# Will this change to a Trainium2 kernel pass its check?

The kernel runs 3 model parts in a row (falcon3, mt5d, qwen306) on the 8 cores of one Trainium2 chip. It is written with Tile and Bass and kept as a source tree under src/, which a build step joins into one file. The check builds it, runs it in the instruction-level simulator with the race detector on, and compares the outputs with a reference. The source before the change passes.

## The change

~~~diff
--- a/src/falcon3/reduce.py
+++ b/src/falcon3/reduce.py
@@ -1,14 +1,19 @@
 from src.common.arena import BF16
 from src.common.products import added
 from src.falcon3.config import MT5, OUT
-def add_up(k, i, bank):
+def add_up(k, bank):
     p, b = k.f, k.bank[bank]
-    x1 = p.x1_own[:].rearrange("p r (m n) -> p (r m) n", m=2)
-    if i == 0:
-        k.V.wait(added(k, b[:, 0:144], lambda s: p.part_in[0][:, s, :], x1[:, 0:MT5, 0:24]))
-        return k.V.up(k.dve.tensor_copy(k.m.y0[:], b[:, 0:144].rearrange("p (i n) -> p i n", n=24)))
-    added(k, b[:, 0:320], lambda s: p.part_in[1][:, s, 0:320], x1[:, MT5:OUT, :])
-    k.V.wait(added(k, b[:, 320:368], lambda s: p.part_in[1][:, s, 320:368], x1[:, 0:MT5, 24:32], first=False))
+    k.V.wait(added(k, b[:, 0:144], lambda s: p.part_in[0][:, s, :], x1(k)[:, 0:MT5, 0:24]))
+    return k.V.up(k.dve.tensor_copy(k.m.y0[:], b[:, 0:144].rearrange("p (i n) -> p i n", n=24)))
+def x1(k):
+    return k.f.x1_own[:].rearrange("p r (m n) -> p (r m) n", m=2)
+def sums(k, bank):
+    p, b = k.f, k.bank[bank]
+    added(k, b[:, 0:320], lambda s: p.part_in[1][:, s, 0:320], x1(k)[:, MT5:OUT, :])
+    return added(k, b[:, 320:368], lambda s: p.part_in[1][:, s, 320:368], x1(k)[:, 0:MT5, 24:32], first=False)
+def take(k, bank, full):
+    p, b = k.f, k.bank[bank]
+    k.V.wait(full)
     k.dve.tensor_copy(p.y0T[:, MT5:OUT, :], b[:, 0:320].rearrange("p (i n) -> p i n", n=32))
     return k.V.up(k.dve.tensor_copy(p.y0T[:, 0:MT5, 24:32], b[:, 320:368].rearrange("p (i n) -> p i n", n=8)))
 def copy(k):
--- a/src/mt5d/attention.py
+++ b/src/mt5d/attention.py
@@ -70,5 +70,5 @@
     k.V.wait(k.A.up(k.act.activation(inv, inv, ACT.Exp, scale=-1.0)), full)
     p.mix_in = k.V.up(k.dve.tensor_tensor(p.mix[:, lo:lo + n], mix, inv, ALU.mult))
 def send(k):
-    k.x.gather(k.m.mix_all[:], k.m.mix[:], "R p f -> S p R f")
+    return k.x.gather(k.m.mix_all[:], k.m.mix[:], "R p f -> S p R f", late=True)
 
--- a/src/mt5d/cross.py
+++ b/src/mt5d/cross.py
@@ -52,12 +52,14 @@
         for bank, lo, hi in ((g, 0, 512), (3 + g, 512, 640)):
             mm = k.pe.matmul(k.bank[bank][row:row + n, 0:hi - lo], p.qk[half, 0, token:token + n], p.ck[half, lo:hi], start=True, stop=True)
     return k.P.up(mm)
-def maxima(k, g, full, factor):
+def reduced(k, g, full):
+    p = k.m
+    k.V.wait(full)
+    k.dve.reduce_max(p.small[:, g:g + 1], k.bank[g][:], X)
+    return k.V.up(k.dve.reduce_max(p.small[:, 3 + g:4 + g], k.bank[3 + g][:, 0:128], X))
+def shifted(k, g, last, factor):
     p = k.m
     m, m2, r, minus = (p.small[:, i:i + 1] for i in (g, 3 + g, R + g // 2, MINUS + g // 2))
-    k.V.wait(full)
-    k.dve.reduce_max(m, k.bank[g][:], X)
-    last = k.V.up(k.dve.reduce_max(m2, k.bank[3 + g][:, 0:128], X))
     if g != 1:
         k.V.wait(factor)
         last = k.V.up(k.dve.tensor_scalar(minus, r, -1.0, None, ALU.mult))
@@ -90,29 +92,31 @@
     sq.append(squares(k, 2, h_in[2]))
     k.A.wait(q_in)
     q_in = k.A.up(k.act.activation(p.qk[:, 0, 0:128], k.bank[6][:, 0:128], ACT.Copy, scale=SCALE))
-    factor = norms.rsqrt(k, p.small[:, R:R + 1], k.bank[5][:, 0:1], DIM, sums(k, 0, k.bank[5], sq))
-    h_in.append(stream(k, 3, full))
+    full = sums(k, 0, k.bank[5], sq), full
+    h_in.append(stream(k, 3, full[1]))
+    factor = norms.rsqrt(k, p.small[:, R:R + 1], k.bank[5][:, 0:1], DIM, full[0])
     late = squares(k, 3, h_in[3])
+    kept.append(keep(k, 3, h_in[3]))
     k.P.wait(q_in, *kept[:2])
-    ready = [maxima(k, 0, scores(k, 0), factor)]
-    kept.append(keep(k, 3, h_in[3]))
-    second = scores(k, 1)
-    memory.values(k, 6, 0, 2)
+    full = [scores(k, 0), scores(k, 1)]
     k.P.wait(kept[3])
     q_in = k.P.up(q(k, 1, k.bank[7], range(6)))
-    ready.append(maxima(k, 1, second, factor))
+    last = [reduced(k, 0, full[0])]
     k.V.wait(q_in)
     q_in = k.V.up(k.dve.tensor_scalar(p.qk[:, 0, 128:192], k.bank[7][:, 0:64], SCALE, None, ALU.mult))
+    ready = [shifted(k, 0, last[0], factor)]
+    ready.append(shifted(k, 1, reduced(k, 1, full[1]), factor))
     read, factor = norms.power(k, p.small[:, R + 1:R + 2], k.bank[5][:, 0:1], DIM, sums(k, 1, k.bank[5], [late, factor]))
-    values = memory.values(k, 6, 2, 4, 256)
     k.P.wait(q_in, read, kept[2])
-    ready.append(maxima(k, 2, scores(k, 2), factor))
-    memory.take_values(k, 6, 0, 4, values, k.V, k.dve.tensor_copy)
+    ready.append(shifted(k, 2, reduced(k, 2, scores(k, 2)), factor))
+    values = memory.values(k, 6, 0, 4)
     own(k, kept)
     done = [exps(k, g, ready[g]) for g in range(3)]
     turn = lambda g: attention.turned(k, p.cp[g], p.cpT[g], [(g, 0, k.V, k.dve.tensor_copy)] + [(3 + g, 2, k.A, k.act.copy)] * (g == 2), done[g])
     weigh = lambda g: attention.weighed(k, g, p.cv, p.cpT[g], 640, turns[g])
-    turns = [turn(0), turn(1)]
+    turns = [turn(0)]
+    memory.take_values(k, 6, 0, 4, values, k.V, k.dve.tensor_copy)
+    turns.append(turn(1))
     k.P.wait(*p.cv_in)
     weighs = [weigh(0)]
     turns.append(turn(2))
--- a/src/schedule.py
+++ b/src/schedule.py
@@ -75,21 +75,19 @@
         down.product(k, (6,))
     with Section(k):
         tables(k, LN_EXP)
-        p.norm.square(p.y0[:], reduce.add_up(k, 0, 4))
+        p.norm.square(p.y0[:], reduce.add_up(k, 4))
         down.product(k, (8,), by_dve=True)
     qkv.send(k, p.y0)
     with Section(k):
         k.w.hold(p.norm.factors(k.bank[5]))
         m_load.cross_attention(k)
-        m_load.head_rows(k, "co")
         down.product(k, (9,))
     qkv.send_factors(k)
     with Section(k):
         down.product(k, (7, 10))
     with Section(k):
         m_attention.run(k)
-    m_attention.send(k)
-    down.send_rest(k, 0, 160)
+    mix = m_attention.send(k)
     with Section(k):
         qkv.gained(k, ("wcq",), "mt5d_g_c")
         cross.residual(k)
@@ -99,9 +97,12 @@
         reduce.copy(k)
         q_attention.zeros(k)
         q_qkv.gains(k)
+    k.x.arrive(mix, block=True)
+    down.send_rest(k, 0, 160)
     with Section(k):
         cross.run(k)
         k.w.hold(p.mix_arrived)
+        m_load.head_rows(k, "co")
         q_load.keys(k, 0, 4)
         m_load.paired(k, "gate", "w_gate")
         m_load.paired(k, "up", "w_up")
@@ -122,6 +123,7 @@
     with Section(k):
         k.w.hold(p.norm.factors(k.bank[6]))
         q_load.front(k, "kv")
+        q_load.values(k, 0, 2)
         tables(k, GELU)
         down.product(k, (14, 15))
     qkv.send_factors(k)
@@ -140,22 +142,21 @@
     with Section(k):
         q_qkv.take_x(k, 4)
         k.w.hold(p.x_arrived)
-        q_load.values(k, 0, 8)
+        q_load.values(k, 2, 8)
         q_load.rest(k)
+        q_load.plain(k, "down", "w_down")
         warm(k, 7, 4)
         q_qkv.run(k, 4, 5, 6, 3)
         warm(k, 7, 5)
         q_attention.scores(k, 4, 5, 6)
-        warm(k, 7, 7)
+        y0 = reduce.sums(k, 1)
         q_attention.turned(k, 4, 5, 6)
         q_attention.mixed(k, 4)
         q_ffn.parts(k, p.wo, p.mix, 2, 2, p.part[0], p.mix_in, p.w_in["wo"])
     q_ffn.send(k, p.sum1, p.part[0])
     with Section(k):
-        k.w.hold_sent(p.part[0])
-        q_load.plain(k, "down", "w_down")
+        reduce.rows(k, (5, 6), reduce.take(k, 1, y0))
         m_reduce.run(k, (3, 4))
-        reduce.rows(k, (5, 6), reduce.add_up(k, 1, 1))
     y0_in = reduce.send(k)
     y1_in = m_reduce.send(k)
     with Section(k):
~~~

## Review

The diff moves send_rest behind a new k.x.arrive(mix, block=True), and moves head_rows, values and plain loads between sections of src/schedule.py. This look asks which sections stand around those moves and in what order they run.

~~~text
$ cat -n src/schedule.py | sed -n '60,139p'
60	        for group in (2, 3):
61	            load.gate_up(k, group)
62	        load.down(k, 0, 4)
63	        k.w.depth = 6
64	        ffn.finish(k, lambda: tables(k, SILU))
65	        down.first(k)
66	        down.product(k, (4, 5))
67	        m_load.self_attention(k, lambda i: load.down(k, 1, 4, ((0,), (1,), (2, 3))[i]))
68	        load.down(k, 2, 4)
69	    down.send(k)
70	def mt5d(k):
71	    p = k.m
72	    with Section(k):
73	        qkv.gained(k, ("wq", "wk", "wv"), "mt5d_g_a")
74	        down.others(k, 6)
75	        down.product(k, (6,))
76	    with Section(k):
77	        tables(k, LN_EXP)
78	        p.norm.square(p.y0[:], reduce.add_up(k, 0, 4))
79	        down.product(k, (8,), by_dve=True)
80	    qkv.send(k, p.y0)
81	    with Section(k):
82	        k.w.hold(p.norm.factors(k.bank[5]))
83	        m_load.cross_attention(k)
84	        m_load.head_rows(k, "co")
85	        down.product(k, (9,))
86	    qkv.send_factors(k)
87	    with Section(k):
88	        down.product(k, (7, 10))
89	    with Section(k):
90	        m_attention.run(k)
91	    m_attention.send(k)
92	    down.send_rest(k, 0, 160)
93	    with Section(k):
94	        qkv.gained(k, ("wcq",), "mt5d_g_c")
95	        cross.residual(k)
96	        memory.turn(k, range(5), (3, 4, 5, 6, 3))
97	        memory.keys(k, (4, 5))
98	        memory.take_values(k, 6, 4, 5, memory.values(k, 6, 4, 5), k.V, k.dve.tensor_copy)
99	        reduce.copy(k)
100	        q_attention.zeros(k)
101	        q_qkv.gains(k)
102	    with Section(k):
103	        cross.run(k)
104	        k.w.hold(p.mix_arrived)
105	        q_load.keys(k, 0, 4)
106	        m_load.paired(k, "gate", "w_gate")
107	        m_load.paired(k, "up", "w_up")
108	        m_load.plain(k, "down", "w_down")
109	        q_load.keys(k, 4, 8)
110	        k.w.hold(p.wo_free)
111	        q_load.front(k, "q")
112	        out.parts(k, "wco", (0, 1, 2, 5))
113	    out.send(k)
114	    with Section(k):
115	        k.turner.run(k, 7, (4, 6, 7))
116	        down.product(k, (11, 12))
117	    with Section(k):
118	        out.take(k, 5, p.x[:])
119	        p.norm.begin(p.x[:], "mt5d_g_m", p.x_in, p.h)
120	        down.product(k, (13,), by_dve=True)
121	    qkv.send(k, p.h)
122	    with Section(k):
123	        k.w.hold(p.norm.factors(k.bank[6]))
124	        q_load.front(k, "kv")
125	        tables(k, GELU)
126	        down.product(k, (14, 15))
127	    qkv.send_factors(k)
128	    with Section(k):
129	        k.turner.run(k, 6, (4, 5, 7))
130	    with Section(k):
131	        m_ffn.run(k)
132	    m_ffn.send_next(k)
133	    out.send(k)
134	def qwen306(k):
135	    p = k.q
136	    with Section(k):
137	        tables(k, LN_EXP)
138	        k.turner.run(k, 3, (4, 5, 6))
139	    down.send_rest(k, 160, 368)
~~~

The diff calls gather with late=True and arrive with block=True on k.x. This look asks where gather, arrive, late and block are defined or used in src/.

~~~text
$ grep -rnE 'def gather|def arrive|late=|block=|\.arrive\(|\.gather\(|mix_arrived' src
src/schedule.py:104:        k.w.hold(p.mix_arrived)
src/qwen306/ffn.py:10:    k.x.gather(dst[:], src[:], "R p f -> S p R f")
src/common/exchange.py:21:        self.arrive(arrival)
src/common/exchange.py:22:    def arrive(self, arrival, block=False):
src/common/exchange.py:25:    def gather(self, dst, src, pattern, late=False):
src/mt5d/cross.py:77:    p.mix_arrived = full[0]
src/mt5d/attention.py:73:    k.x.gather(k.m.mix_all[:], k.m.mix[:], "R p f -> S p R f")
src/mt5d/ffn.py:54:    k.x.gather(k.m.next_in[:], k.m.next[:].rearrange("p i n -> p (i n)"), "R p f -> S p R f")
src/mt5d/qkv.py:11:    k.x.gather(k.m.h_all[:], own[:].rearrange("p i n -> p (i n)"), "R p f -> S p R f")
src/mt5d/qkv.py:13:    k.x.gather(k.m.r_all[:], k.m.r[:], "R p f -> S p R f")
src/falcon3/attention.py:48:    k.x.gather(k.f.mix_all[t][:], k.f.mix[t][:], "R p f -> S p R f")
src/falcon3/wo.py:41:    k.x.gather(k.f.x1_all[t][:], k.f.x1g[t][:], "R p f -> S p R f")
src/falcon3/wo.py:43:    k.x.gather(k.f.ssq_all[:], k.f.ssq[:], "R p f -> S (R p) f")
~~~

The grep places arrive at src/common/exchange.py:22 and gather at line 25, and schedule.py:91-92 shows send_rest directly after the mix gather. This look asks what arrive waits for and what late and block alter.

~~~text
$ cat -n src/common/exchange.py | sed -n '1,60p'
1	from concourse import mybir
2	from concourse.libnrt import ArmIdentity, get_dma_mask_from_physical
3	ARMS = 128
4	def core_of(arm, rank):
5	    first = int(arm) - int(arm) % 8
6	    chip = [ArmIdentity(first + q, n=ARMS) for q in range(8)]
7	    return next(a.pa for a in chip if a.logical % 8 == rank)
8	def route(arm, source, target):
9	    return get_dma_mask_from_physical(core_of(arm, source).phys, core_of(arm, target).phys)
10	class Exchange:
11	    def __init__(self, k, sems, shared):
12	        self.tc = k.tc
13	        self.block = k.tc.collective(replica_groups=[list(range(8))], sems=sems, shared_outs=shared)
14	        self.cc = self.block.__enter__()
15	        self.free = list(self.cc.sems)
16	    def send(self, dst, src, late, **pattern):
17	        sem = self.free.pop(0)
18	        arrival = sem, self.cc.remote_dma_broadcast_einops(dst, src, remote_sem=sem, **pattern), dst
19	        if late:
20	            return arrival
21	        self.arrive(arrival)
22	    def arrive(self, arrival, block=False):
23	        sem, inc, dst = arrival
24	        self.cc.wait_inc(sem, inc, acquire=[dst], block_collective=block)
25	    def gather(self, dst, src, pattern, late=False):
26	        return self.send(dst, src, late, repeat=pattern)
27	    def scatter(self, dst, src, pattern):
28	        self.send(dst, src, False, rearrange=pattern)
29	    def to_first(self, dst, slot, src):
30	        sem = self.free.pop(0)
31	        for arm in self.tc.SwitchCoreId([mybir.EngineType.Pool], n=ARMS):
32	            rank, target = arm.logical % 8, core_of(arm, 0)
33	            self.cc.remote_dma(slot(rank), src, remote_sem=sem, pid=target.pnc, routing_id=target.rid,
34	                               dma_engine_mask=route(arm, rank, 0))
35	        return sem, dst
36	    def first_has(self, *arrivals):
37	        for arm in self.tc.SwitchCoreId([mybir.EngineType.Pool], n=ARMS):
38	            if arm.logical % 8 == 0:
39	                for sem, dst in arrivals:
40	                    self.cc.wait_inc(sem, sum(route(arm, r, 0).bit_count() for r in range(8)), acquire=[dst])
41	    def close(self):
42	        self.block.__exit__(None, None, None)
~~~

The diff reorders score banks, memory.values and the takes inside run of src/mt5d/cross.py. This look asks what each bank and each wait in that file is.

~~~text
$ cat -n src/mt5d/cross.py | sed -n '1,80p'
1	from src.common import norms, softmax
2	from src.common.kernel import ACT, ALU, X, ds
3	from src.mt5d import attention, memory, out
4	from src.mt5d.config import DIM, GROUPS, HALVES, OWN, SCALE
5	PARTS = (((0, 1), 0, 6), ((2, 3), 0, 6), ((4, 5), 0, 6), (tuple(range(6)), 6, 2))
6	BANKS = (0, 1, 2, 7)
7	R, MINUS = 12, 14
8	def part(i):
9	    tiles, core, n = PARTS[i]
10	    return slice(tiles[0], tiles[-1] + 1), slice(24 * core, 24 * core + 24 * n)
11	def residual(k):
12	    for (tiles, core, n), bank in zip(PARTS, BANKS):
13	        for i in tiles:
14	            at = 24 * n * (i - tiles[0])
15	            mm = k.pe.matmul(k.bank[bank][:, at:at + 24 * n].rearrange("p (r n) -> p r n", r=n), k.c.ident[:],
16	                             k.m.h_all[:, core:core + n, 24 * i:24 * i + 24], start=i == tiles[0], stop=False, skip_group_check=True)
17	    k.P.up(mm)
18	def product_of(k, i):
19	    tiles, _, n = PARTS[i]
20	    return k.bank[BANKS[i]][:, 0:24 * n * len(tiles)].rearrange("p (i n) -> p i n", n=24 * n)
21	def stream(k, i, full):
22	    k.A.wait(full)
23	    return k.A.up(k.act.copy(k.m.xh[(slice(None), *part(i))], product_of(k, i)))
24	def keep(k, i, after):
25	    k.V.wait(after)
26	    return k.V.up(k.dve.tensor_copy(k.m.xs[(slice(None), *part(i))], product_of(k, i)))
27	def squares(k, i, h_in):
28	    at = (slice(None), *part(i))
29	    k.A.wait(h_in)
30	    return k.A.up(k.act.activation(k.m.xsq[at], k.m.xh[at], ACT.Square))
31	def own(k, after):
32	    k.G.wait(*after)
33	    k.m.x_in = k.G.up(k.pool.tensor_copy(k.m.x[:], k.m.xs[:, :, ds(k.rank * OWN, OWN)]))
34	def q(k, t, bank, tiles):
35	    p = k.m
36	    lo, n = HALVES[t]
37	    for j in tiles:
38	        mm = k.pe.matmul(bank[:, 0:n], p.wcq[:, j, :], p.xh[:, j, lo:lo + n], start=j == 0, stop=j == 5)
39	    return mm
40	def sums(k, t, bank, after):
41	    p = k.m
42	    lo, n = HALVES[t]
43	    k.P.wait(*after)
44	    for row in range(0, 128, n):
45	        for j in range(6):
46	            mm = k.pe.matmul(bank[row:row + n, 0:1], p.xsq[:, j, lo:lo + n], k.c.ones[:, 0:1], start=j == 0, stop=j == 5)
47	    return k.P.up(mm)
48	def scores(k, g):
49	    p = k.m
50	    for head, token, n, row in GROUPS[g]:
51	        half = slice(64 * head, 64 * head + 64)
52	        for bank, lo, hi in ((g, 0, 512), (3 + g, 512, 640)):
53	            mm = k.pe.matmul(k.bank[bank][row:row + n, 0:hi - lo], p.qk[half, 0, token:token + n], p.ck[half, lo:hi], start=True, stop=True)
54	    return k.P.up(mm)
55	def maxima(k, g, full, factor):
56	    p = k.m
57	    m, m2, r, minus = (p.small[:, i:i + 1] for i in (g, 3 + g, R + g // 2, MINUS + g // 2))
58	    k.V.wait(full)
59	    k.dve.reduce_max(m, k.bank[g][:], X)
60	    last = k.V.up(k.dve.reduce_max(m2, k.bank[3 + g][:, 0:128], X))
61	    if g != 1:
62	        k.V.wait(factor)
63	        last = k.V.up(k.dve.tensor_scalar(minus, r, -1.0, None, ALU.mult))
64	    k.V.wait(last)
65	    return k.V.up(k.dve.scalar_tensor_tensor(m, m, m2, minus, ALU.max, ALU.mult))
66	def exps(k, g, ready):
67	    p = k.m
68	    m, scale = (p.small[:, i:i + 1] for i in (g, R + g // 2))
69	    softmax.exps(k, p.cp[g][:, 0:512], k.bank[g][:], m, scale, ready)
70	    return softmax.exps(k, p.cp[g][:, 512:640], k.bank[3 + g][:, 0:128], m, scale, ready)
71	def run(k):
72	    p = k.m
73	    mix, w = p.mix_all, p.wo
74	    product = lambda i, tiles, n: out.product(k, out.side_by_side(k.bank[BANKS[i]], n, PARTS[i][0][0]), w, mix, tiles, 24 * PARTS[i][1], n, first=False)
75	    k.P.wait(*p.w_in["wo"], *p.w_in["wcq"])
76	    full = [k.P.up(product(u, PARTS[u][0], 144)) for u in range(3)]
77	    p.mix_arrived = full[0]
78	    h_in, kept, sq = [], [], []
79	    for u in range(3):
80	        h_in.append(stream(k, u, full[u]))
~~~

The diff's hunk at cross.py:90 replaces the order of scores, maxima and values. This look asks what the remaining lines of run say and how kept, q_in and factor flow through them.

~~~text
$ cat -n src/mt5d/cross.py | sed -n '80,135p'
80	        h_in.append(stream(k, u, full[u]))
81	        kept.append(keep(k, u, h_in[u]))
82	        if u < 2:
83	            sq.append(squares(k, u, h_in[u]))
84	    k.P.wait(h_in[1])
85	    q(k, 0, k.bank[6], range(4))
86	    product(3, (0, 1, 2), 48)
87	    k.P.wait(h_in[2])
88	    q_in = k.P.up(q(k, 0, k.bank[6], (4, 5)))
89	    p.wo_free = full = k.P.up(product(3, (3, 4, 5), 48))
90	    sq.append(squares(k, 2, h_in[2]))
91	    k.A.wait(q_in)
92	    q_in = k.A.up(k.act.activation(p.qk[:, 0, 0:128], k.bank[6][:, 0:128], ACT.Copy, scale=SCALE))
93	    factor = norms.rsqrt(k, p.small[:, R:R + 1], k.bank[5][:, 0:1], DIM, sums(k, 0, k.bank[5], sq))
94	    h_in.append(stream(k, 3, full))
95	    late = squares(k, 3, h_in[3])
96	    k.P.wait(q_in, *kept[:2])
97	    ready = [maxima(k, 0, scores(k, 0), factor)]
98	    kept.append(keep(k, 3, h_in[3]))
99	    second = scores(k, 1)
100	    memory.values(k, 6, 0, 2)
101	    k.P.wait(kept[3])
102	    q_in = k.P.up(q(k, 1, k.bank[7], range(6)))
103	    ready.append(maxima(k, 1, second, factor))
104	    k.V.wait(q_in)
105	    q_in = k.V.up(k.dve.tensor_scalar(p.qk[:, 0, 128:192], k.bank[7][:, 0:64], SCALE, None, ALU.mult))
106	    read, factor = norms.power(k, p.small[:, R + 1:R + 2], k.bank[5][:, 0:1], DIM, sums(k, 1, k.bank[5], [late, factor]))
107	    values = memory.values(k, 6, 2, 4, 256)
108	    k.P.wait(q_in, read, kept[2])
109	    ready.append(maxima(k, 2, scores(k, 2), factor))
110	    memory.take_values(k, 6, 0, 4, values, k.V, k.dve.tensor_copy)
111	    own(k, kept)
112	    done = [exps(k, g, ready[g]) for g in range(3)]
113	    turn = lambda g: attention.turned(k, p.cp[g], p.cpT[g], [(g, 0, k.V, k.dve.tensor_copy)] + [(3 + g, 2, k.A, k.act.copy)] * (g == 2), done[g])
114	    weigh = lambda g: attention.weighed(k, g, p.cv, p.cpT[g], 640, turns[g])
115	    turns = [turn(0), turn(1)]
116	    k.P.wait(*p.cv_in)
117	    weighs = [weigh(0)]
118	    turns.append(turn(2))
119	    weighs += [weigh(1), weigh(2)]
120	    for t in range(2):
121	        attention.divided(k, t, *weighs[t + 1])
~~~

The diff calls memory.values(k, 6, 0, 4) once where two calls stood, the second with an offset of 256. This look asks which banks and columns values and take_values of src/mt5d/memory.py use.

~~~text
$ cat -n src/mt5d/memory.py | sed -n '1,50p'
1	from src.common.arena import BF16
2	def turn(k, tiles, banks):
3	    p, c, free = k.m, k.c, {}
4	    k.P.wait(*p.w_in["mem"])
5	    for t, bank in zip(tiles, banks):
6	        b = k.bank[bank].bitcast(BF16)
7	        k.P.wait(free.get(bank))
8	        for j in range(6):
9	            full = k.pe.transpose(b[:, 128 * j:128 * j + 128], p.mem[:, t, j::6], c.ident[:])
10	        line, copy = (k.A, k.act.copy) if t % 2 else (k.V, k.dve.tensor_copy)
11	        line.wait(k.P.up(full))
12	        free[bank] = line.up(copy(p.memT[:, :, 128 * t:128 * t + 128], b[:, 0:768].rearrange("p (j n) -> p j n", j=6)))
13	        p.memT_in.append(free[bank])
14	def keys(k, banks):
15	    p = k.m
16	    k.P.wait(*p.memT_in, *p.w_in["wck"])
17	    for bank, lo, hi, line, copy in ((banks[0], 0, 512, k.V, k.dve.tensor_copy), (banks[1], 512, 640, k.A, k.act.copy)):
18	        b = k.bank[bank]
19	        for j in range(6):
20	            mm = k.pe.matmul(b[:, 0:hi - lo], p.wck[:, j, :], p.memT[:, j, lo:hi], start=j == 0, stop=j == 5)
21	        line.wait(k.P.up(mm))
22	        line.up(copy(p.ck[:, lo:hi], b[:, 0:hi - lo]))
23	def values(k, bank, lo, hi, at=0):
24	    p, b = k.m, k.bank[bank]
25	    k.P.wait(*p.memT_in, *p.w_in["wcv"])
26	    for t in range(lo, hi):
27	        c = at + 128 * (t - lo)
28	        for j in range(6):
29	            mm = k.pe.matmul(b[:, c:c + 128], p.memT[:, j, 128 * t:128 * t + 128], p.wcv[:, j, :], start=t == lo and j == 0, stop=j == 5,
30	                             skip_group_check=True)
31	    return k.P.up(mm)
32	def take_values(k, bank, lo, hi, full, line, copy):
33	    p = k.m
34	    line.wait(full)
35	    p.cv_in.append(line.up(copy(p.cv[:, lo:hi, :], k.bank[bank][:, 0:128 * (hi - lo)].rearrange("p (t n) -> p t n", n=128))))
~~~

The hunk at schedule.py:140 moves reduce.sums(k, 1) between scores and turned and moves the down load forward. This look asks what the sections from line 134 on hold and where bank 1 could be used.

~~~text
$ cat -n src/schedule.py | sed -n '134,190p'
134	def qwen306(k):
135	    p = k.q
136	    with Section(k):
137	        tables(k, LN_EXP)
138	        k.turner.run(k, 3, (4, 5, 6))
139	    down.send_rest(k, 160, 368)
140	    with Section(k):
141	        q_qkv.take_x(k, 4)
142	        k.w.hold(p.x_arrived)
143	        q_load.values(k, 0, 8)
144	        q_load.rest(k)
145	        warm(k, 7, 4)
146	        q_qkv.run(k, 4, 5, 6, 3)
147	        warm(k, 7, 5)
148	        q_attention.scores(k, 4, 5, 6)
149	        warm(k, 7, 7)
150	        q_attention.turned(k, 4, 5, 6)
151	        q_attention.mixed(k, 4)
152	        q_ffn.parts(k, p.wo, p.mix, 2, 2, p.part[0], p.mix_in, p.w_in["wo"])
153	    q_ffn.send(k, p.sum1, p.part[0])
154	    with Section(k):
155	        k.w.hold_sent(p.part[0])
156	        q_load.plain(k, "down", "w_down")
157	        m_reduce.run(k, (3, 4))
158	        reduce.rows(k, (5, 6), reduce.add_up(k, 1, 1))
159	    y0_in = reduce.send(k)
160	    y1_in = m_reduce.send(k)
161	    with Section(k):
162	        p.x_in = q_ffn.total(k, p.sum1, 5, p.x, p.x0)
163	        p.norm.begin(p.x[:], "qwen306_g_m", p.x_in, p.h)
164	        warm(k, 7, 3)
165	        factor = p.norm.factors(k.bank[6])
166	        tables(k, SILU)
167	    with Section(k):
168	        hid = q_ffn.hidden(k, factor, 0)
169	    with Section(k):
170	        q_ffn.parts(k, p.down, p.hid, 3, 2, p.part[1], hid, p.w_in["down"])
171	        warm(k, 7, 8)
172	    sum2_in = k.x.to_first(p.sum2[:], lambda r: p.sum2[:, r, :], p.part[1][:])
173	    k.x.first_has(y0_in, sum2_in, y1_in)
174	    k.is_first = k.sp_rank == 0
175	    reduce.store(k)
176	    with Section(k):
177	        y2 = q_ffn.total(k, p.sum2, 3, p.y2T, p.x)
178	        q_ffn.rows(k, y2, (5, 6))
179	    m_reduce.store(k)
180	    q_ffn.store(k)
181	def run(tc, ins, outs):
182	    k = Kernel(tc, ins, outs)
183	    k.c = Consts(k)
184	    k.f, k.m, k.q = plan.Plan(k.arena), m_plan.Plan(k.arena), q_plan.Plan(k.arena)
185	    f, m, q = k.f, k.m, k.q
186	    m.norm = Columns(k, m_config.TILES, m_config.OWN, m_config.DIM, m.sq, m.r)
187	    q.norm = Columns(k, q_config.TILES, q_config.SEQ, q_config.DIM, q.sq, q.r)
188	    k.turner = cache.Turner(k)
189	    into = (*f.mix_all, *f.x1_all, f.ssq_all, f.x1_own, *f.part_in, m.h_all, m.r_all, m.mix_all, m.part_in, m.next_in, q.sum1, q.sum2)
190	    k.x = Exchange(k, 21, [t[:] for t in into] + [t[:, :] for t in (k.y0_all, k.y1_all)])
~~~

Lines 134-180 and cross.py gave the orders. Bank 6 in cross.run is guarded by q_in and cv_in. Open hazards are bank 1 under the early reduce.sums, q values and down loaded earlier over live tiles, sums awaited across Sections, and send_rest's source held longer. From schedule.py:148-151, which banks and waits do qwen306's scores, turned and mixed use?

~~~text
$ cat -n src/qwen306/attention.py | sed -n '1,80p'
1	from src.common import softmax
2	from src.common.arena import BF16
3	from src.common.kernel import ALU, X
4	from src.qwen306.config import SCALE
5	def zeros(k):
6	    p = k.q
7	    k.pool.memset(p.qrow[:], 0.0)
8	    k.pool.memset(p.sum2[:], 0.0)
9	    p.zeroed = k.G.up(k.pool.memset(p.qpad[:], 0.0))
10	def scores(k, A, B, C):
11	    p, c = k.q, k.c
12	    b, n = k.bank[C], k.bank[A]
13	    k.P.wait(p.k_in, p.pad_in, p.v_in)
14	    new = k.P.up(k.pe.matmul(n[:, 0:16], p.qrow[:].rearrange("p j n -> p (j n)"), p.k[:], start=True, stop=True))
15	    for i in range(4):
16	        for j in range(4):
17	            mm = k.pe.matmul(b[32 * j:32 * j + 32, :], p.qpad[:, 4 * j + i, :], p.kT[:, 4 * j + i, :], start=i == 0, stop=i == 3)
18	    full = k.P.up(mm)
19	    k.V.wait(new)
20	    m, m2, r, r2 = (p.small[:, i:i + 1] for i in range(4))
21	    k.V.wait(k.V.up(k.dve.tensor_tensor(p.s2[:], n[:, 0:16], c.pair[:], ALU.add)))
22	    k.dve.reduce_max(m2, p.s2[:], X)
23	    k.V.wait(full)
24	    ready = softmax.shift(k, m, SCALE, k.V.up(k.dve.reduce_max(m, b[:], X)), m2)
25	    softmax.exps(k, p.p[:, 0:512], b[:], m, SCALE, ready, r)
26	    done = softmax.exps(k, p.p[:, 512:528], p.s2[:], m, SCALE, ready, r2)
27	    p.p_in, p.inverse = done, softmax.inverse(k, r, done, r2)
28	def turned(k, A, B, C):
29	    p, c, r = k.q, k.c, k.q.small[:, 2:3]
30	    t = k.bank[B].bitcast(BF16)
31	    k.P.wait(p.p_in)
32	    k.pe.transpose(t[0:16, 512:640], p.p[:, 512:528], c.ident[:])
33	    for i in range(4):
34	        mm = k.pe.transpose(t[:, 128 * i:128 * i + 128], p.p[:, 128 * i:128 * i + 128], c.ident[:])
35	    k.V.wait(k.P.up(mm))
36	    k.dve.tensor_copy(p.pT[0:16, 4, :].rearrange("p (j n) -> p j n", j=4), t[0:16, 512:640].rearrange("p (j n) -> p j n", j=4)[:, :, 0:8])
37	    p.pT_in = k.V.up(k.dve.tensor_copy(p.pT[:, 0:4, :].rearrange("p t (j n) -> p t j n", j=4),
38	                                      t[:, 0:512].rearrange("p (t j n) -> p t j n", t=4, j=4)[:, :, :, 0:8]))
39	    k.P.wait(p.inverse)
40	    s = k.bank[C]
41	    k.A.wait(k.P.up(k.pe.matmul(s[:, 0:32], r.to_broadcast([128, 128]), c.ident_f[:].rearrange("p (j n) -> p j n", j=4)[:, :, 0:8], start=True, stop=True)))
42	    p.inv_in = k.A.up(k.act.copy(p.inv[:], s[:, 0:32]))
43	def mixed(k, A):
44	    p = k.q
45	    k.P.wait(p.pT_in)
46	    o = k.bank[A]
47	    k.pe.matmul(o[:, 0:32], p.v[:], p.pT[0:16, 4, :], start=True, stop=False, skip_group_check=True)
48	    for i in range(16):
49	        k.P.wait(p.w_in["v_past"][i // 2])
50	        for t in range(4):
51	            mm = k.pe.matmul(o[:, 2 * i:2 * i + 2], p.v_past[i // 2][:, i % 2, t, :], p.pT[:, t, 2 * i:2 * i + 2], start=False, stop=t == 3, skip_group_check=True)
52	    k.V.wait(k.P.up(mm), p.inv_in)
53	    order = "p (b g) -> p g b"
54	    p.mix_in = k.V.up(k.dve.tensor_tensor(p.mix[:], o[:, 0:32].rearrange(order, g=2), p.inv[:].rearrange(order, g=2), ALU.mult))
~~~

Attention.py lines 10-54 take banks only from the arguments, 4, 5 and 6, so bank 1 stays apart there. Still open is where the down weights, values, part, part_in and y0T of the diff lie. This look asks which lines place them in the arenas of the three Plan classes named at schedule.py:184.

~~~text
$ grep -rnE '(self|p)\.(part|part_in|down|v_past|wo|y0T|y0_all|kv|co|wco|mix|mix_all|qpad|qrow|sum1|sum2|x1_own|hid|w_down|wd|mem|memT|cp|cpT|kT|gate|up|arena)(,.*)? = |place\(|arena\.(at|take|new|tile|free)|"(v_past|down|co|wco)"[^)]*:' src
src/qwen306/plan.py:7:        self.v_past, self.k_rows = ([B.take(f"q_{n}{h}", [128, 2, 4, 128], BF16, (F_FFN2 + 1, last)) for h in range(8)]
src/qwen306/plan.py:9:        self.kT = a.region("A", 24).take("q_kT", [128, 16, 512], BF16, (M_CO, Q_ATT))
src/qwen306/plan.py:11:        self.gate, self.up = (C.take("q_" + n, [128, 8, 384], BF16, (M_FFN, Q_FFN)) for n in ("gate", "up"))
src/qwen306/plan.py:12:        self.sum1 = a.region("X").take("q_sum1", [128, 8, 128], BF16, (M_CO, Q_OUT))
src/qwen306/plan.py:13:        self.sum2 = a.region("B0", 29.5).take("q_sum2", [128, 8, 128], BF16, (M_CO, Q_OUT))
src/qwen306/plan.py:19:        self.wo = A.take("q_wo", [128, 2, 1024], BF16, late)
src/qwen306/plan.py:20:        self.down = A.take("q_down", [128, 3, 1024], BF16, late)
src/qwen306/plan.py:23:        self.qpad = E.take("q_qpad", [128, 16, 32], BF16, live)
src/qwen306/plan.py:24:        self.qrow = E.take("q_qrow", [128, 4, 32], BF16, live)
src/qwen306/plan.py:40:        self.mix = E.take("q_mix", [128, 2, 16], BF16, live)
src/qwen306/plan.py:41:        self.part = [E.take(f"q_part{i}", [128, 128], BF16, live) for i in range(2)]
src/qwen306/plan.py:44:        self.hid = E.take("q_hid", [128, 3, 16], BF16, live)
src/common/arena.py:19:    def place(self, name, shape, dtype, at, live):
src/common/arena.py:37:        self.arena, self.at, self.end = arena, at, end
src/common/arena.py:39:        t = self.arena.place(name, shape, dtype, self.at, live)
src/common/kernel.py:19:        self.arena = Arena(nc)
src/common/kernel.py:23:        self.y0_all = nc.dram_tensor("y0_all", [256, 2048], BF16)
src/mt5d/plan.py:8:        self.mem = A.take("m_mem", [128, 5, 768], BF16, (F_DOWN, M_CROSS))
src/mt5d/plan.py:9:        self.memT = A.take("m_memT", [128, 6, 640], BF16, (F_DOWN, M_CROSS))
src/mt5d/plan.py:11:        self.wo = A.take("m_wo", [128, 6, 768], BF16, (F_FFN, M_CROSS))
src/mt5d/plan.py:18:        self.wco = D.take("m_wco", [128, 768], BF16, (F_FRONT, M_CO))
src/mt5d/plan.py:22:        self.gate = B.take("m_gate", [128, 6, 256], BF16, (F_FFN2, M_FFN))
src/mt5d/plan.py:23:        self.up = B.take("m_up", [128, 6, 256], BF16, (F_FFN2, M_FFN))
src/mt5d/plan.py:24:        self.down = B.take("m_down", [128, 2, 768], BF16, (F_FFN2, M_FFN))
src/mt5d/plan.py:27:        self.mix_all = B.take("m_mix_all", [128, 8, 192], BF16, (M_SELF, M_CROSS))
src/mt5d/plan.py:28:        self.part_in = B.take("m_part_in", [128, 8, 144], BF16, (M_SELF, Q_ATT))
src/mt5d/plan.py:30:        self.part = B.take("m_part", [128, 8, 6, 24], BF16, (M_SELF, Q_ATT))
src/mt5d/plan.py:32:        self.hid = B.take("m_hid", [128, 2, 192], BF16, (M_FFN, M_FFN))
src/mt5d/plan.py:48:        self.mix = S.take("m_mix", [128, 192], BF16, live)
src/mt5d/plan.py:57:        self.cp = [S.take(f"m_cp{g}", [128, 640], BF16, (M_CROSS, M_CROSS)) for g in range(3)]
src/mt5d/plan.py:58:        self.cpT = [S.take(f"m_cpT{g}", [128, 5, 128], BF16, (M_CROSS, M_CROSS)) for g in range(3)]
src/build.py:20:    return SRC.parent / (module.replace(".", "/") + ".py")
src/build.py:47:        self.prefix = "" if name == "src.main" else name.removeprefix("src.").replace(".", "_") + "__"
src/build.py:181:    def place(name):
src/build.py:186:                place(x)
src/build.py:191:            place(name)
src/build.py:195:        where.append((len(out), name.replace(".", "/") + ".py"))
src/falcon3/plan.py:12:        self.wo = A.take("f_wo", [128, 16, 256], BF16, (F_FRONT, F_WO2))
src/falcon3/plan.py:14:        self.gate, self.up = ([r.take(f"f_{n}{g}", [128, 4, 1024], BF16, (F_FRONT, F_FFN)) for g in range(4)] for r, n in zip(B, ("gate", "up")))
src/falcon3/plan.py:17:        self.down = [C.take(f"f_down{i}", [128, 8, 128 * (DOWN[i + 1] - DOWN[i])], BF16, (F_FFN, M_CO)) for i in range(3)]
(47 lines in all)
~~~

The grep placed q_down and q_wo in a region A with a phase called late (src/qwen306/plan.py:19-20), v_past through B.take at line 7 and q_kT at A 24 until Q_ATT. This look, following line 19, asks which offsets and phases these tiles have.

~~~text
$ cat -n src/qwen306/plan.py | sed -n '1,50p'
1	from src.common.arena import BF16, F32
2	from src.common.stages import F_FFN2, M_CO, M_FFN, Q_ATT, Q_FFN, Q_OUT, Q_QKV
3	class Plan:
4	    def __init__(self, a):
5	        self.w_in = {}
6	        B = a.region("B1")
7	        self.v_past, self.k_rows = ([B.take(f"q_{n}{h}", [128, 2, 4, 128], BF16, (F_FFN2 + 1, last)) for h in range(8)]
8	                                    for n, last in (("v_past", Q_ATT), ("k_rows", Q_QKV)))
9	        self.kT = a.region("A", 24).take("q_kT", [128, 16, 512], BF16, (M_CO, Q_ATT))
10	        C = a.region("C")
11	        self.gate, self.up = (C.take("q_" + n, [128, 8, 384], BF16, (M_FFN, Q_FFN)) for n in ("gate", "up"))
12	        self.sum1 = a.region("X").take("q_sum1", [128, 8, 128], BF16, (M_CO, Q_OUT))
13	        self.sum2 = a.region("B0", 29.5).take("q_sum2", [128, 8, 128], BF16, (M_CO, Q_OUT))
14	        A = a.region("A")
15	        late = (M_CO, Q_OUT)
16	        self.wq = A.take("q_wq", [128, 8, 256], BF16, late)
17	        self.wk = A.take("q_wk", [128, 8, 128], BF16, late)
18	        self.wv = A.take("q_wv", [128, 8, 128], BF16, late)
19	        self.wo = A.take("q_wo", [128, 2, 1024], BF16, late)
20	        self.down = A.take("q_down", [128, 3, 1024], BF16, late)
21	        E = a.region("E", 0, 8)
22	        live = (M_CO, Q_OUT)
23	        self.qpad = E.take("q_qpad", [128, 16, 32], BF16, live)
24	        self.qrow = E.take("q_qrow", [128, 4, 32], BF16, live)
25	        self.x = E.take("q_x", [128, 8, 16], F32, live)
26	        self.x0 = E.take("q_x0", [128, 8, 16], BF16, live)
27	        self.h = E.take("q_h", [128, 8, 16], BF16, live)
28	        self.sq = E.take("q_sq", [128, 8, 16], BF16, live)
29	        self.r = E.take("q_r", [128, 16], F32, live)
30	        self.col = E.take("q_col", [16, 1], F32, live)
31	        self.u, self.usq, self.ur, self.t, self.gain, self.gain_cos = (
32	            E.take("q_" + n, [128, 48], F32, live) for n in ("u", "usq", "ur", "t", "gain", "gain_cos"))
33	        self.inv = E.take("q_inv", [128, 32], F32, live)
34	        self.k = E.take("q_k", [128, 16], BF16, live)
35	        self.v = E.take("q_v", [16, 128], BF16, live)
36	        self.s2 = E.take("q_s2", [128, 16], F32, live)
37	        self.small = E.take("q_small", [128, 8], F32, live)
38	        self.p = E.take("q_p", [128, 528], BF16, live)
39	        self.pT = E.take("q_pT", [128, 5, 32], BF16, live)
40	        self.mix = E.take("q_mix", [128, 2, 16], BF16, live)
41	        self.part = [E.take(f"q_part{i}", [128, 128], BF16, live) for i in range(2)]
42	        self.g = E.take("q_g", [128, 2, 48], F32, live)
43	        self.act = E.take("q_act", [128, 48], F32, live)
44	        self.hid = E.take("q_hid", [128, 3, 16], BF16, live)
45	        S = a.region("S", 13, 5)
46	        self.y2T = S.take("q_y2T", [128, 8, 16], BF16, (Q_FFN, Q_OUT))
47	        self.y2r = S.take("q_y2r", [16, 1024], BF16, (Q_FFN, Q_OUT))
~~~

Plan lines 15-20 hold q_down apart from q_kT at A 24 and q_wo from M_CO to Q_OUT, so its move overlaps none of those tiles. attention.py:49 indexes w_in v_past by i // 2, while the diff splits values into 0-2 and 2-8. Do the loads called at schedule.py:143 append to that list or replace it?

~~~text
$ cat -n src/qwen306/load.py | sed -n '1,60p'
1	def paired(k, name, source):
2	    dst = getattr(k.q, name)
3	    src = k.ins["qwen306_" + source].rearrange("(c p m) n -> p c (m n)", p=128, m=2)
4	    k.q.w_in[name] = [k.w.load(dst, dst[:].rearrange("p (c m) n -> p c (m n)", m=2), src)]
5	def plain(k, name, source):
6	    dst = getattr(k.q, name)
7	    k.q.w_in[name] = [k.w.load(dst, dst[:], k.ins["qwen306_" + source].rearrange("(k p) n -> p k n", p=128))]
8	def past(k, name, source, lo, hi):
9	    src = k.ins[source].rearrange("b o (p t) d -> p (b o) (t d)", p=128)
10	    for h in range(lo, hi):
11	        dst = getattr(k.q, name)[h]
12	        mark = k.w.load(dst, dst[:].rearrange("p b t d -> p b (t d)"), src[:, 2 * h:2 * h + 2, :])
13	        k.q.w_in.setdefault(name, []).append(mark)
14	def keys(k, lo, hi):
15	    past(k, "k_rows", "qwen306_k_past", lo, hi)
16	def front(k, names):
17	    for n in names:
18	        paired(k, "w" + n, "w_" + n)
19	def values(k, lo, hi):
20	    past(k, "v_past", "qwen306_v_past", lo, hi)
21	def rest(k):
22	    plain(k, "wo", "w_o")
23	    paired(k, "gate", "w_gate")
24	    paired(k, "up", "w_up")
~~~

load.py:13 appends through setdefault, so the split of values keeps eight marks in order. Left open are y0, raised by k.P in one Section and awaited by k.V in the next, and what block_collective does. This look, following kernel.py:19-23 from the grep, asks how Kernel makes its lines.

~~~text
$ cat -n src/common/kernel.py | sed -n '1,80p'
1	import concourse.bass as bass
2	from concourse import mybir
3	from src.common.arena import BF16, Arena
4	from src.common.lines import Engine, Line
5	from src.common.stream import Batch, Stream
6	ACT = mybir.ActivationFunctionType
7	ALU = mybir.AluOpType
8	X = mybir.AxisListType.X
9	ds = bass.ds
10	class Kernel:
11	    def __init__(self, tc, ins, outs):
12	        self.tc, self.nc, self.ins, self.outs = tc, tc.nc, ins, outs
13	        self.counters, self.section = [], None
14	        nc = tc.nc
15	        self.P, self.A, self.V, self.G, self.S = (Line(self, e, n) for e, n in (
16	            (nc.tensor, "pe"), (nc.scalar, "act"), (nc.vector, "dve"), (nc.gpsimd, "pool"), (nc.sync, "sp")))
17	        self.pe, self.act, self.dve, self.pool = (Engine(line) for line in (self.P, self.A, self.V, self.G))
18	        self.sp = nc.sync
19	        self.arena = Arena(nc)
20	        self.bank = self.arena.bank
21	        self.w = Stream(self)
22	        self.batch = [Batch(self, f"c{i}", line) for i, line in enumerate((self.A, self.A, self.G))]
23	        self.y0_all = nc.dram_tensor("y0_all", [256, 2048], BF16)
24	        self.y1_all = nc.dram_tensor("y1_all", [192, 768], BF16)
~~~

kernel.py:15 makes each line a Line built once per engine in Kernel, but lines 1-24 do not show how a Line counts, how Stream queues loads, or what a Section does at its edges. Those points and the effect of block_collective remain open. The load list hazard and the placement of q_down among q tiles were worked through on printed lines.

## Verdict

1. The change reorders cross.run, delays the mix arrival and send_rest(0, 160), loads q values and down earlier, and sums y0 into bank 1 one Section earlier.
2. cross.py: scores 0 and 1 write banks 0, 3, 1, 4 after P waits on q_in and kept[:2]. Both already stood there. q into bank 7 still waits on kept[3]; scores 2 (banks 2, 5) still waits on read and kept[2]. Closed.
3. Bank 6: values 0-4 follow the q_in wait after the ACT copy at line 92. take_values waits on values, and P waits on cv_in before weigh(0). Closed.
4. shifted(0) waits on factor before writing minus; shifted(1) follows behind its k.V.wait on the mark of reduced(1), which DVE raises after that write, and stands before norms.power. Closed.
5. load.py:13 appends marks, so values 0-2 and 2-8 keep the index of attention.py:49. plan.py:7 has v_past live from F_FFN2 + 1. q_down lies in A before kT at 24, live from M_CO. Closed among q tiles; earlier owners of A and B1 were not all read.
6. Bank 1: qwen306 scores, turned and mixed take banks 4, 5, 6, and warm is passed 7. take passes y0 to k.V.wait. That a mark holds across Sections, and the earlier readers of bank 1, are open, likely safe because p.x_in crosses likewise.
7. The late arrival weighs most: exchange.py:24 still acquires mix_all ahead of cross.run. block_collective, Stream order and the dropped hold_sent stay open, likely harmless.

Forecast: passes.

## The check

~~~text
tile_stack_falcon3_mt5d_qwen306.py: 41 modules, 1877 lines
Relative error of output 0 in the simulator: 4.505e-03
Relative error of output 1 in the simulator: 7.318e-03
Relative error of output 2 in the simulator: 7.252e-03
1 passed
~~~

## What the pass rests on

The check passed, with errors between 4.5e-03 and 7.4e-03. In the changed run, take_values follows turn(0) on DVE, so the mark of turn(0) may no longer cover the copy into p.cv. This look asks which marks turned and weighed in src/mt5d/attention.py wait for, and which operands weighed uses.

~~~text
$ cat -n src/mt5d/attention.py | sed -n '18,75p'
18	        half = slice(64 * head, 64 * head + 64)
19	        mm = k.pe.matmul(b[row:row + rows, 0:n], p.qk[half, 0, token:token + rows], p.qk[half, 1, 0:n], start=False, stop=True, skip_group_check=True)
20	    return k.P.up(mm)
21	def exps(k, g, full):
22	    p = k.m
23	    rows = k.bank[3 + g][:, 0:KEYS[g]]
24	    m = p.small[:, g:g + 1]
25	    k.V.wait(full)
26	    ready = softmax.shift(k, m, SCALE, k.V.up(k.dve.reduce_max(m, rows, X)))
27	    return softmax.exps(k, p.p[g][:], rows, m, SCALE, ready)
28	def turned(k, p, pT, banks, rows):
29	    keys, tiles, marks = p.shape[1], pT.shape[1], []
30	    k.P.wait(rows)
31	    for i, (bank, lo, line, copy) in enumerate(banks):
32	        hi = banks[i + 1][1] if i + 1 < len(banks) else tiles
33	        n = min(128, keys - 128 * lo)
34	        b = k.bank[bank].bitcast(BF16)
35	        for t in range(lo, hi):
36	            full = k.pe.transpose(b[0:n, 128 * (t - lo):128 * (t - lo) + 128], p[:, 128 * t:128 * t + n], k.c.ident[:])
37	        line.wait(k.P.up(full))
38	        marks.append(line.up(copy(pT[0:n, lo:hi, :], b[0:n, 0:128 * (hi - lo)].rearrange("p (t n) -> p t n", n=128))))
39	    return marks
40	def weighed(k, g, v, pT, keys, turns):
41	    c, tiles, marks = k.c, range(-(-keys // 128)), []
42	    k.P.wait(*turns)
43	    for bank, lhsT in zip(HALF_BANKS[g // 2], (lambda at, t, head: c.ones[at, 0:64], lambda at, t, head: v[at, t, 64 * head:64 * head + 64])):
44	        for head, token, n, row in GROUPS[g]:
45	            for t in tiles:
46	                at = slice(0, min(128, keys - 128 * t))
47	                mm = k.pe.matmul(k.bank[bank][64 * head:64 * head + 64, token:token + n], lhsT(at, t, head), pT[at, t, row:row + n],
48	                                 start=t == 0, stop=t == tiles[-1], skip_group_check=True)
49	        marks.append(k.P.up(mm))
50	    return marks
51	def run(k):
52	    p = k.m
53	    qkv.run(k)
54	    masked(k)
55	    full = [scores(k, g) for g in range(3)]
56	    done = [exps(k, g, full[g]) for g in range(3)]
57	    qkv.turn_v(k)
58	    turns = [turned(k, p.p[g], p.pT[g], [(g, 0, k.V, k.dve.tensor_copy)] + [(3 + g, 1, k.A, k.act.copy)] * (g == 2), done[g]) for g in range(3)]
59	    k.P.wait(p.v_in)
60	    marks = [weighed(k, g, p.v, p.pT[g], KEYS[g], turns[g]) for g in range(3)]
61	    for t in range(2):
62	        divided(k, t, *marks[t + 1])
63	def divided(k, t, sums, full):
64	    p = k.m
65	    lo, n = HALVES[t]
66	    total, mix = (k.bank[i][:, lo:lo + n] for i in HALF_BANKS[t])
67	    inv = p.inv[:, lo:lo + n]
68	    k.A.wait(sums)
69	    k.A.wait(k.A.up(k.act.activation(inv, total, ACT.Ln)))
70	    k.V.wait(k.A.up(k.act.activation(inv, inv, ACT.Exp, scale=-1.0)), full)
71	    p.mix_in = k.V.up(k.dve.tensor_tensor(p.mix[:, lo:lo + n], mix, inv, ALU.mult))
72	def send(k):
73	    return k.x.gather(k.m.mix_all[:], k.m.mix[:], "R p f -> S p R f", late=True)
~~~

attention.py:42-47 shows that weighed waits for turns alone and reads v and pT; line 30 makes turned wait for its exps. In the changed run, the DVE copy of values 0 to 4 follows the mark of turn(0). This look asks whether the wait on p.cv_in before weigh(0) is what keeps PE from reading p.cv too early.

k.P.wait(*p.cv_in) guards the p.cv read of weigh(0) against the DVE copy in take_values. Before the change that copy preceded both turned copies on DVE, so the turns[0] mark covered it too. Now it follows the copy of turn(0), and PE awaits turns[1] after weigh(0) has been issued. Without the wait, the PE matmuls of weigh(0) and the DVE write of m_cv are unordered, which should be a data race or a read of unwritten bytes.

~~~diff
--- a/src/mt5d/cross.py
+++ b/src/mt5d/cross.py
@@ -117,7 +117,6 @@
     turns = [turn(0)]
     memory.take_values(k, 6, 0, 4, values, k.V, k.dve.tensor_copy)
     turns.append(turn(1))
-    k.P.wait(*p.cv_in)
     weighs = [weigh(0)]
     turns.append(turn(2))
     weighs += [weigh(1), weigh(2)]
~~~

The run should fail on m_cv in weigh(0) of src/mt5d/cross.py: likely a RaceCondition between the DVE tensor_copy of memory.py:35 and the PE matmul of attention.py:47, or an uninitialized read there.

~~~text
tile_stack_falcon3_mt5d_qwen306.py: 41 modules, 1876 lines
E   concourse.bass_interp.WorkerFailure: Worker process crashed during simulation: 1 (exit code 1), 2 (exit code 1), 3 (exit code 1), 4 (exit code 1), 5 (exit code 1), 6 (exit code 1), 7 (exit code 1), 8 (exit code 1)
E   Worker 1 raised RuntimeError: Attempt to read data for sbuf tensor timed_kernel/m_cv_189 (id: 102) accessed memory that's uninitialized [len(self.mem_ids) = 200]
E   caused by RuntimeError: in instruction I-2261: OpDebugInfo(OpDebugInfoData { op_name: None, tensorizer_id: None, filename: Some("tile_stack_falcon3_mt5d_qwen306.py"), lineno: Some(88), bass_funcname: Some("common_lines__Engine.__getattr__.<locals>.call"), kernel_name: Some("test_tile_stack_falcon3_mt5d_qwen306:timed_kernel"), 
E   (The other workers' errors are in this exception's `raised`, and on stderr.)
1 failed
~~~

## Why

In src/mt5d/cross.py, the change places take_values after turn(0). DVE's copy into p.cv[:, 0:4] (memory.py:35) therefore follows the copy whose mark weigh(0) awaits through turns[0]; before the change it preceded that copy. What still holds PE back is k.P.wait(*p.cv_in) ahead of weigh(0), and the changed kernel passed with it. With that one line removed, the run stopped on an uninitialized read of m_cv; the message is not the race detector's. The runs do not isolate the later mix arrival, the earlier loads, the dropped hold_sent or reduce.sums on bank 1, so they do not show what makes those safe. In the source before the change and in the version that passed, take_values adds its mark to cv_in before PE waits on that list, and weigh(0) comes after the wait.

Read before the verdict: src/schedule.py:60-139, src/common/exchange.py:1-60, src/mt5d/cross.py:1-80, src/mt5d/cross.py:80-135, src/mt5d/memory.py:1-50, src/schedule.py:134-190, src/qwen306/attention.py:1-80, src/qwen306/plan.py:1-50, src/qwen306/load.py:1-60, src/common/kernel.py:1-80.
